# Will this change to a Trainium2 kernel pass its check?

The kernel runs 3 model parts in a row (lintf, moonenc, read2) on the 8 cores of one Trainium2 chip. It is written with Tile and Bass and kept as a source tree under src/, which a build step joins into one file. The check builds it, runs it in the instruction-level simulator with the race detector on, and compares the outputs with a reference. The source before the change passes.

## The change

~~~diff
--- a/src/lintf/program.py
+++ b/src/lintf/program.py
@@ -66,7 +66,8 @@
     start(K)
     spin(4, 15)
     heads(K, spin)
-    spin(5, 12)
+    fill.window(K, WINDOWS[0])
+    spin(4, 3)
     merge.sums(K)
     spin(5, 10)
     merge.normed(K)
@@ -75,7 +76,8 @@
     tables(K)
     moonenc.prepare(K)
     K.act.preload_act_table(AF.Gelu_apprx_tanh)
-    spin(4, 15)
+    spin(4, 12)
+    fill.wait_all(K, K.pe, WINDOWS[0].stop)
     mlp.up(K, 0)
     mlp.up(K, 1)
     for i in (0, 1):
@@ -92,7 +94,7 @@
     K.act.preload_act_table(AF.Exp)
     mlp.bias(K)
     mlp.total(K, 0)
-    fill.window(K, WINDOWS[0])
+    fill.window(K, WINDOWS[1])
     for p in (1, 2, 3):
         mlp.total(K, p)
     mlp.result(K)
--- a/src/moonenc/program.py
+++ b/src/moonenc/program.py
@@ -19,7 +19,7 @@
     K.pool.sem_inc(T.vec, 1)
     for e in (K.pe, K.act, K.dve):
         e.wait_ge(T.vec, 6)
-    fill.wait_all(K, K.pe, WINDOWS[0].stop)
+    fill.wait_all(K, K.pe, WINDOWS[1].stop)
     for l in range(2):
         x = M.x0
         if l == 0:
@@ -34,7 +34,7 @@
             late.window(K, LC.LATE_WINDOWS[0])
             spin(4, 2)
         else:
-            fill.window(K, WINDOWS[2])
+            fill.window(K, WINDOWS[3])
             spin(4, 1)
         normed.turned(K, M.hT, C.GAIN + 2 * l, 0, T.peA, T.acA, T.dvA, l * C.PE_A, l * C.AC_A, l * C.DV_A, rows=3)
         spin(4, 2)
@@ -42,26 +42,26 @@
         project.turn_by_position(K, l)
         if l == 0:
             late.window(K, LC.LATE_WINDOWS[1])
-            spin(0, 6)
+            spin(0, 3)
             late.send(K, 0)
             late.wait_all(K, K.pe, LC.LATE_WINDOWS[1].stop)
         else:
             fill.free(K)
-            fill.window(K, WINDOWS[3])
-            fill.wait_all(K, K.pe, WINDOWS[3].stop)
+            fill.window(K, WINDOWS[4])
+            fill.wait_all(K, K.pe, WINDOWS[4].stop)
             K.pe.wait_ge(T.acC, C.AC_C)
         attend.run(K, l)
         if l == 0:
             late.window(K, LC.LATE_WINDOWS[2])
-            fill.window(K, WINDOWS[1])
-            mlp.merge(K, l, lambda: (late.window(K, LC.LATE_WINDOWS[3]), spin(0, 5), fill.wait_all(K, K.pe, WINDOWS[1].stop)))
+            fill.window(K, WINDOWS[2])
+            mlp.merge(K, l, lambda: (late.window(K, LC.LATE_WINDOWS[3]), spin(0, 5), fill.wait_all(K, K.pe, WINDOWS[2].stop)))
             late.send(K, 1)
             late.wait_all(K, K.pe, 12)
         else:
             late.total(K, 1)
             spin(0, 3)
-            mlp.merge(K, l, lambda: (fill.window(K, WINDOWS[4]), spin(0, 2), K.pe.wait_ge(K.lm.y, 3)))
-            fill.wait_all(K, K.pe, WINDOWS[4].stop)
+            mlp.merge(K, l, lambda: (fill.window(K, WINDOWS[5]), spin(0, 3), K.pe.wait_ge(K.lm.y, 3)))
+            fill.wait_all(K, K.pe, WINDOWS[5].stop)
         mlp.hidden(K, l)
         mlp.second(K, l)
 
--- a/src/order.py
+++ b/src/order.py
@@ -1,15 +1,15 @@
 EARLY = ("l.g_a", "l.b_a", "l.g_m", "l.b_m", "l.b_mup", "m.g_a0", "m.g_m0", "m.g_a1", "m.g_m1")
 FIRST = (
     "l.x0", "l.x1", "l.x2", "l.x3", "l.b_k", "l.b_q", "l.b_v", "l.wk", "l.wq", "l.x4", "l.wv", "l.x5",
-    "l.b_o", "l.wo0", "l.wo1", "l.wu0", "l.wu1", "l.wd", "l.b_mdown", "m.b_dn",
+    "l.b_o", "l.wo0", "l.wo1", "l.wu0", "l.wu1", "l.wd", "r.tab0", "l.b_mdown", "m.b_dn",
 )
 OWN = ("l.xo", "m.cos", "m.sin")
 REST = (
     ("lm", "land_mix", 16), ("lm", "out_mix", 16), "m.up00", "m.up01", "m.b_up0",
-    ("lm", "land_h3", 16), ("lm", "out_h", 64), "r.tab0", "m.wq0", "m.wk0", "m.wv0",
-    ("lm", "land_p3", 16), ("lm", "out_p", 64), "m.wo0", "r.tab1",
+    ("lm", "land_h3", 16), ("lm", "out_h", 64), "r.tab1", "m.wq0", "m.wk0", "m.wv0",
+    ("lm", "land_p3", 16), ("lm", "out_p", 64), "m.wo0", "r.tab2",
     ("mm", "land_qkv0", 16), ("mm", "out_qkv0", 32), "m.dn00", "m.dn01", "m.wq1", "m.wk1", "m.wv1",
-    ("mm", "land_mix0", 16), ("mm", "out_mix0", 16), "r.tab2", "r.tab3",
+    ("mm", "land_mix0", 16), ("mm", "out_mix0", 16), "r.tab3",
     ("mm", "peC", 3), "m.wo1", ("mm", "peC", 8), "m.up10", "m.up11", "m.b_up1",
     ("mm", "land_qkv1", 16), ("mm", "out_qkv1", 32), "m.dn10", "m.dn11", "r.g_m", "r.g_out", "r.tab4",
     ("mm", "land_mix1", 16), ("mm", "out_mix1", 16), "r.gate", "r.up", "r.wd", "r.tab5",
--- a/src/read2/config.py
+++ b/src/read2/config.py
@@ -2,16 +2,17 @@
 KB, KP = 6, 96
 GROUPS, TILES = 6, 8
 HALF = 288
-SLOT = (1, 2, 3, 0, 4, 5)
+SLOT = (2, 1, 3, 0, 4, 5)
 _WINDOWS = (
+    ((5, "act"), (6, "dve"), (5, "act"), (6, "dve")),
     ((5, "act"), (6, "dve"), (5, "act")),
-    ((2, "act"), (3, "dve"), (2, "act")),
+    ((2, "dve"),),
     ((5, "act"), (6, "act")),
-    ((5, "act"), (7, "act"), (6, "act"), (5, "dve"), (7, "dve"), (6, "dve")),
-    ((5, "act"), (7, "act"), (6, "act"), (5, "act")),
+    ((5, "act"), (7, "act"), (6, "act"), (5, "dve"), (7, "dve")),
+    ((5, "act"), (7, "act")),
     ((5, "act"), (7, "act"), (6, "act"), (4, "dve"), (5, "dve"), (7, "dve")),
     ((6, "act"), (7, "dve"), (6, "act")),
-    ((6, "act"), (7, "act"), (4, "dve")),
+    ((6, "act"), (7, "act"), (4, "dve"), (5, "dve")),
 )
 _BLOCKS = [(g, b) for g in range(6) for b in range(4)]
 UNITS = _BLOCKS[:12] + [(0, 4), (1, 4), (2, 4)] + _BLOCKS[12:16] + [(3, 4)] + _BLOCKS[16:20] + [(4, 4)] + _BLOCKS[20:] + [(5, 4)]
--- a/src/read2/program.py
+++ b/src/read2/program.py
@@ -6,16 +6,16 @@
         warm.spin(K.pe, K.c.ident, banks.bank(K.pairs, 3), count)
     K.dve.wait_ge(K.mm.dvC, 15)
     mlp.enter(K)
-    fill.window(K, WINDOWS[5])
+    fill.window(K, WINDOWS[6])
     spin(3)
     mlp.hidden(K)
     spin(4)
     mlp.partial(K)
-    fill.window(K, WINDOWS[6])
+    fill.window(K, WINDOWS[7])
     mlp.residual(K)
     spin(5)
     mlp.total(K)
-    fill.window(K, WINDOWS[7])
+    fill.window(K, WINDOWS[8])
     spin(5)
 def leave(K):
     readout.run(K)
~~~

## Review

The diff adds a fill.window call in the front of src/lintf/program.py, between heads and merge.sums, and shifts each WINDOWS index after it. This look reads that file from line 1 to line 80: which instructions, waits and banks stand around the new window and the new fill.wait_all?

~~~text
$ cat -n src/lintf/program.py | sed -n '1,80p'
1	from src.common import banks, exchange, warm
2	from src.common.names import AF
3	from src.lintf import merge, mix, mlp, norm1, project
4	from src.moonenc import program as moonenc
5	from src.moonenc.project import tables
6	from src.read2 import fill
7	from src.read2.config import WINDOWS
8	def start(K):
9	    K.c.make(K.pool, K.made)
10	    K.pool.memset(K.l.va[:], 1.0).then_inc(K.made, 1)
11	    K.pool.memset(K.l.state[:], 0.0).then_inc(K.made, 1)
12	    exchange.credit(K.pool, K.lm.ready, K.lm.out_ready)
13	    K.c.picker(K.nc, K.made)
14	    K.pe.wait_ge(K.made, 3)
15	def heads(K, spin):
16	    norm1.rows(K)
17	    norm1.turns(K, 0)
18	    norm1.columns(K)
19	    spin(4, 3)
20	    norm1.turns(K, 1)
21	    merge.columns(K)
22	    spin(4, 2)
23	    norm1.turns(K, 2)
24	    spin(4, 5)
25	    norm1.out(K, 0, K.act, range(6))
26	    project.sums(K, 0, "kqv")
27	    project.elu_act(K, 0)
28	    project.elu_dve(K, 0, "k")
29	    for i in range(3, 6):
30	        norm1.turns(K, i)
31	    spin(7, 3)
32	    norm1.out(K, 1, K.dve, range(4, 8))
33	    norm1.out(K, 1, K.act, range(4))
34	    project.v_out(K, 0)
35	    project.elu_dve(K, 0, "q")
36	    def between():
37	        mix.turned_k(K, 0)
38	        mix.scores(K, 0)
39	    project.sums(K, 1, "kq", between)
40	    for h in range(2):
41	        mix.masked(K, 0, h)
42	    project.elu_act(K, 1)
43	    mix.states(K, 0)
44	    project.sums(K, 1, "v")
45	    project.v_out(K, 1)
46	    for s in "kq":
47	        project.elu_dve(K, 1, s)
48	    mix.scores(K, 1)
49	    mix.turned_k(K, 1)
50	    mix.outputs(K, 0)
51	    for h in range(2):
52	        mix.masked(K, 1, h)
53	    mix.states(K, 1)
54	    mix.divided(K, 0)
55	    spin(7, 1)
56	    mix.outputs(K, 1)
57	    mix.divided(K, 1)
58	    mix.turned(K, 0)
59	    merge.residual(K)
60	    spin(5, 2)
61	    mix.turned(K, 1)
62	    mix.send(K)
63	def run(K):
64	    def spin(bank, count):
65	        warm.spin(K.pe, K.c.ident, banks.bank(K.pairs, bank), count)
66	    start(K)
67	    spin(4, 15)
68	    heads(K, spin)
69	    spin(5, 12)
70	    merge.sums(K)
71	    spin(5, 10)
72	    merge.normed(K)
73	    merge.turned(K)
74	    merge.spread(K)
75	    tables(K)
76	    moonenc.prepare(K)
77	    K.act.preload_act_table(AF.Gelu_apprx_tanh)
78	    spin(4, 15)
79	    mlp.up(K, 0)
80	    mlp.up(K, 1)
~~~

Those lines showed the new window coming right after mix.turned(K, 1) and mix.send at lines 61-62, before merge.sums at line 70; of the banks they showed those of the spins, not those of the window. The diff calls fill.window and fill.wait_all, from src/read2/fill.py by the import at line 6. How does this module use banks, semaphores and counts for each unit?

~~~text
$ grep -rnE '.*' src/read2/fill.py
1:from src.common import banks, gaps, mm
2:from src.common.names import AF, P
3:from src.common.stream import RING
4:from src.read2 import config as C
5:from src.order import N
6:def wait_all(K, engine, units):
7:    engine.wait_ge(K.rm.fd, gaps.count(C.FILL, units, "dve"))
8:    engine.wait_ge(K.rm.fa, gaps.count(C.FILL, units, "act"))
9:def free(K):
10:    K.pool.wait_ge(K.lm.out_b, 16 * 2)
11:    K.pool.sem_inc(K.mm.vec, 1)
12:    for e in (K.act, K.dve):
13:        e.wait_ge(K.mm.vec, 7)
14:def turns(K, units):
15:    pe, R = K.pe, K.r
16:    for u in units:
17:        g, b = C.UNITS[u]
18:        for w in gaps.before(C.FILL, u):
19:            by = C.FILL[w][1]
20:            pe.wait_ge(K.rm.fd if by == "dve" else K.rm.fa, gaps.count(C.FILL, w + 1, by))
21:        load = N[f"r.tab{g}"]
22:        pe.wait_ge(K.ring[load % RING], 16 * (load // RING + 1))
23:        out = banks.half(K.pairs, C.FILL[u][0])
24:        if b < 4:
25:            pairs = [(out[:, t * P : (t + 1) * P], R.tab[:, g * C.TILES + t, b * P : (b + 1) * P]) for t in range(C.TILES)]
26:        else:
27:            pairs = [(out[64 * (t // 4) : 64 * (t // 4) + 64, (t % 4) * P : (t % 4 + 1) * P], R.tab[:, g * C.TILES + t, 512:]) for t in range(C.TILES)]
28:        mm.turn(pe, K.c.ident, pairs).then_inc(K.rm.fp, 1)
29:def out(K, units, engine):
30:    R = K.r
31:    for u in units:
32:        if C.FILL[u][1] != engine:
33:            continue
34:        g, b = C.UNITS[u]
35:        src = banks.half(K.pairs, C.FILL[u][0])
36:        dst, src = (R.tabT[:, C.SLOT[g], b, :], src) if b < 4 else (R.tab4[:, g, :], src[:, :512])
37:        if engine == "dve":
38:            K.dve.wait_ge(K.rm.fp, u + 1)
39:            K.dve.tensor_copy(dst, src).then_inc(K.rm.fd, 1)
40:        else:
(46 lines in all)
~~~

fill.py lines 18-28 showed the PE waiting for the earlier units that gaps.before names and for one ring count of r.tab{g}, then turning into banks.half; lines 36-39 showed SLOT[g] choosing the place in tabT. The diff changes SLOT and _WINDOWS in src/read2/config.py: how are FILL, WINDOWS and the memory places derived there?

~~~text
$ grep -rnE '.*' src/read2/config.py
1:D, WIDE, EXTRA, HID, OWN, EPS = 576, 416, 160, 192, 16, 1e-6
2:KB, KP = 6, 96
3:GROUPS, TILES = 6, 8
4:HALF = 288
5:SLOT = (1, 2, 3, 0, 4, 5)
6:_WINDOWS = (
7:    ((5, "act"), (6, "dve"), (5, "act")),
8:    ((2, "act"), (3, "dve"), (2, "act")),
9:    ((5, "act"), (6, "act")),
10:    ((5, "act"), (7, "act"), (6, "act"), (5, "dve"), (7, "dve"), (6, "dve")),
11:    ((5, "act"), (7, "act"), (6, "act"), (5, "act")),
12:    ((5, "act"), (7, "act"), (6, "act"), (4, "dve"), (5, "dve"), (7, "dve")),
13:    ((6, "act"), (7, "dve"), (6, "act")),
14:    ((6, "act"), (7, "act"), (4, "dve")),
15:)
16:_BLOCKS = [(g, b) for g in range(6) for b in range(4)]
17:UNITS = _BLOCKS[:12] + [(0, 4), (1, 4), (2, 4)] + _BLOCKS[12:16] + [(3, 4)] + _BLOCKS[16:20] + [(4, 4)] + _BLOCKS[20:] + [(5, 4)]
18:FILL = sum(_WINDOWS, ())
19:_ENDS = [sum(map(len, _WINDOWS[: n + 1])) for n in range(len(_WINDOWS))]
20:WINDOWS = [range(end - len(w), end) for w, end in zip(_WINDOWS, _ENDS)]
~~~

fill.py lines 1-5 name the helper modules banks, gaps, mm and stream of src/common; their contents are not shown yet. This look searches src/ for tabT, tab4, the r.tab loads and R.tab: where is the destination of the early copies placed?

~~~text
$ grep -rnE 'tabT|tab4|r\.tab|R\.tab|"tab"|\bSLOT\b|\.half\(|def (half|bank|before|count)|RING\b' src
src/schedule.py:51:    both = [K.c.ident, K.r.h2A, K.r.rmsA, K.r.tab, K.r.tabT, K.r.tab4, *K.pairs]
src/common/banks.py:4:def bank(pairs, k):
src/common/banks.py:6:def half(pairs, k):
src/common/stream.py:1:RING = 16
src/common/stream.py:3:    return [tc.alloc_semaphore(f"load{k}") for k in range(RING)]
src/common/stream.py:11:        if n >= RING:
src/common/stream.py:12:            queue.wait_ge(K.ring[n % RING], 16 * (n // RING))
src/common/stream.py:13:        queue.dma_start(*loads[name]).then_inc(K.ring[n % RING], 16)
src/common/gaps.py:1:def count(table, units, engine):
src/common/gaps.py:3:def before(table, u):
src/order.py:9:    ("lm", "land_h3", 16), ("lm", "out_h", 64), "r.tab0", "m.wq0", "m.wk0", "m.wv0",
src/order.py:10:    ("lm", "land_p3", 16), ("lm", "out_p", 64), "m.wo0", "r.tab1",
src/order.py:12:    ("mm", "land_mix0", 16), ("mm", "out_mix0", 16), "r.tab2", "r.tab3",
src/order.py:14:    ("mm", "land_qkv1", 16), ("mm", "out_qkv1", 32), "m.dn10", "m.dn11", "r.g_m", "r.g_out", "r.tab4",
src/order.py:15:    ("mm", "land_mix1", 16), ("mm", "out_mix1", 16), "r.gate", "r.up", "r.wd", "r.tab5",
src/moonenc/mlp.py:3:from src.common.stream import RING
src/moonenc/mlp.py:9:    K.pe.wait_ge(K.ring[n % RING], 16 * (n // RING + 1))
src/moonenc/mlp.py:31:        out = banks.half(K.pairs, 6 * n)
src/moonenc/mlp.py:34:        src, dst = banks.half(K.pairs, 6 * n)[: C.KP, : 2 * C.OWN], M.mT[:, 2 * n : 2 * n + 2, :].rearrange("p b t -> p (b t)")
src/moonenc/project.py:3:from src.common.stream import RING
src/moonenc/project.py:10:        pool.wait_ge(K.ring[N["m." + n] % RING], 16 * (N["m." + n] // RING + 1))
src/moonenc/project.py:23:        pe.wait_ge(K.ring[load % RING], 16 * (load // RING + 1))
src/moonenc/normed.py:31:        bank = banks.half(K.pairs, 2 * pair + n)
src/moonenc/normed.py:35:        bank = banks.half(K.pairs, 2 * pair + n)
src/moonenc/attend.py:8:    k0, k1, q0, q1 = (banks.half(K.pairs, n)[:52] for n in (4, 5, 7, 6))
src/moonenc/attend.py:48:    out = banks.half(K.pairs, 4 + i % 2)
src/moonenc/attend.py:52:    T, src, dst = K.mm, banks.half(K.pairs, 4 + i % 2)[:, :768], K.m.pT[:, i % 2].rearrange("p t q -> p (t q)")
src/read2/config.py:5:SLOT = (1, 2, 3, 0, 4, 5)
src/read2/readout.py:7:    a, b = (banks.half(K.pairs, n) for n in (2, 3))
src/read2/readout.py:25:            mm.chain(pe, out[n], [(R.h2T[:, b, :], R.tabT[:, C.SLOT[g], b, n * 512 : (n + 1) * 512])], start=b == 0, stop=False)
src/read2/readout.py:28:        last = mm.chain(pe, out[n], [(R.h2T[half, 4, :], R.tab4[half, g, :])], start=False)
src/read2/readout.py:57:    out = banks.half(K.pairs, 4 + g % 2)
src/read2/readout.py:82:        pairs = [(R.pT[:, g % 2, v, :], R.tab[:, g * C.TILES + v, n * C.HALF : (n + 1) * C.HALF]) for v in range(C.TILES)]
src/read2/mlp.py:3:from src.common.stream import RING
src/read2/mlp.py:8:    engine.wait_ge(K.ring[n % RING], 16 * (n // RING + 1))
src/read2/mlp.py:40:    turned = [banks.half(K.pairs, n)[: C.KP, :384] for n in range(2)]
src/read2/mlp.py:63:    out = banks.half(K.pairs, 3)[: C.KP, :256]
src/read2/plan.py:17:        self.tab = Zone(nc, "table", "r").put("tab", [P, GROUPS * TILES, D], BF)
src/read2/plan.py:19:        self.tabT = Zone(nc, "mlp", "r", span=span).put("tabT", [P, GROUPS, 4, 1024], BF)
src/read2/plan.py:21:        self.tab4 = z.put("tab4", [P, GROUPS, 512], BF)
(70 lines in all)
~~~

src/read2/plan.py line 19 places tabT in Zone "mlp" with a span, line 17 tab in Zone "table", while config.py lines 17-20 give the unit numbering. SLOT 2 for group 0 replaces SLOT 1. Which offsets, spans and other tensors share those zones, so who lies at slots 1 and 2 of tabT?

~~~text
$ grep -rnE 'Zone|\.put\(|\.over\(|span|_ZONES|ZONES|^[A-Z_]+ *=.*(KB|[0-9]{4})|"(mlp|table)"' src
src/common/arena.py:1:ZONES = {}
src/common/arena.py:2:BASE = 16512
src/common/arena.py:6:        ZONES[name] = (at, size)
src/common/arena.py:8:_lay([("const", 6656), ("turnw", 37440), ("table", 55296), ("read", 13120),
src/common/arena.py:9:      ("wo", 16384), ("mlp", 16384), ("qkv", 8192), ("x", 12288), ("norm", 12288), ("hid", 6144), ("keep", 28256)])
src/common/arena.py:10:END = max(a + n for a, n in ZONES.values())
src/common/arena.py:11:class Zone:
src/common/arena.py:12:    def __init__(self, nc, zone, layer, span=None):
src/common/arena.py:13:        self.nc, self.layer, (self.start, self.size) = nc, layer, ZONES[zone]
src/common/arena.py:14:        self.size = span or self.size
src/common/consts.py:2:from src.common.arena import Zone
src/common/consts.py:6:        z = Zone(nc, "const", "c")
src/common/consts.py:7:        self.ident = z.put("ident", [P, P], BF)
src/common/consts.py:8:        self.ident1 = z.put("ident1", [97, 96], BF)
src/common/consts.py:9:        self.mask = z.put("mask", [P, P], BF)
src/common/consts.py:10:        self.pick = z.put("pick", [P, 176], BF)
src/common/consts.py:11:        self.ones = z.put("ones", [P, P], BF)
src/common/consts.py:12:        self.half = z.put("half", [P, 1], F32)
src/common/consts.py:13:        self.vec = z.put("vec", [P, 1024], BF)
src/common/consts.py:14:        self.cols = z.put("cols", [P, 64], F32)
src/common/consts.py:15:        self.rows = z.put("rows", [P, 1024], BF)
src/common/consts.py:16:        self.turn_raw = z.put("turn_raw", [96, 2, 16], BF)
src/common/consts.py:17:        self.turn = z.put("turn", [96, 2, 2, 16], F32)
src/moonenc/config.py:3:HID = 1664
src/moonenc/config.py:4:SCALE = 0.138675049
src/moonenc/plan.py:1:from src.common.arena import Zone
src/moonenc/plan.py:6:        z = Zone(nc, "turnw", "m")
src/moonenc/plan.py:7:        self.w = {n: z.put("w" + n, [KP, KB, D], BF) for n in "qkvo"}
src/moonenc/plan.py:8:        self.up = z.put("up", [KP + 1, KB, HID], BF)
src/moonenc/plan.py:9:        self.dn = z.put("dn", [P, HB, D], BF)
src/moonenc/plan.py:10:        z = Zone(nc, "wo", "m")
src/moonenc/plan.py:11:        self.qkvA = z.put("qkvA", [P, 6, 156], BF, at=12288)
src/moonenc/plan.py:12:        self.mixA = z.put("mixA", [OWN, 8, 52], BF)
src/moonenc/plan.py:13:        late = z.put("hi1", [OWN, D], BF, at=8448), z.put("lo1", [OWN, D], BF)
src/moonenc/plan.py:14:        z = Zone(nc, "keep", "m", span=21696)
src/moonenc/plan.py:16:        self.x = z.put("x", [OWN, D], F32)
src/moonenc/plan.py:17:        self.xh = z.put("xh", [OWN, D], BF)
src/moonenc/plan.py:18:        self.hT = z.put("hT", [KP, KB, OWN], BF)
src/moonenc/plan.py:19:        self.hM = z.put("hM", [KP + 1, KB, OWN], BF)
src/moonenc/plan.py:20:        self.qkv = z.put("qkv", [OWN, 8, 3, 52], BF)
(139 lines in all)
~~~

The tabT grep pointed to src/common/banks.py lines 4-6 for bank and half and to src/common/gaps.py for before and count, used by fill.py lines 7, 18 and 23. Which physical banks does half(k) take, and which earlier units does the PE wait for?

~~~text
$ grep -rnE . src/common
src/common/mm.py:1:def chain(pe, out, pairs, start=True, stop=True):
src/common/mm.py:2:    pairs = list(pairs)
src/common/mm.py:3:    for n, (lhsT, rhs) in enumerate(pairs):
src/common/mm.py:4:        last = pe.matmul(out, lhsT, rhs, start=start and n == 0, stop=stop and n == len(pairs) - 1, skip_group_check=True)
src/common/mm.py:5:    return last
src/common/mm.py:6:def turn(pe, ident, pairs):
src/common/mm.py:7:    for out, src in pairs:
src/common/mm.py:8:        rows = src.shape[0]
src/common/mm.py:9:        last = pe.transpose(out, src, ident[:rows, :rows])
src/common/mm.py:10:    return last
src/common/norm.py:1:from src.common.names import AF, OP
src/common/norm.py:2:def moments(dve, st, x, width, chunk=512):
src/common/norm.py:3:    for n, at in enumerate(range(0, width, chunk)):
src/common/norm.py:4:        last = dve.bn_stats(st[:, n, :], x[:, at : min(at + chunk, width)])
src/common/norm.py:5:    return last
src/common/norm.py:6:def inverse(pool, out, var, half):
src/common/norm.py:7:    return pool.tensor_tensor(out, var, half, OP.pow)
src/common/norm.py:8:def center(dve, out, x, mean, rstd):
src/common/norm.py:9:    return dve.tensor_scalar(out, x, mean, rstd, OP.subtract, OP.mult)
src/common/norm.py:10:def minus(dve, out, mean, rstd):
src/common/norm.py:11:    return dve.scalar_tensor_tensor(out, mean, -1.0, rstd, OP.mult, OP.mult)
src/common/norm.py:12:def center_act(act, out, x, nmr, rstd):
src/common/norm.py:13:    return act.activation(out, x, AF.Identity, bias=nmr, scale=rstd)
src/common/warm.py:1:from src.common.names import P
src/common/warm.py:2:def spin(pe, ident, bank, count):
src/common/warm.py:3:    out = bank.rearrange("p (n c) -> p n c", c=P)
src/common/warm.py:4:    rhs = ident[:].unsqueeze(1).to_broadcast([P, 4, P])
src/common/warm.py:5:    for _ in range(count):
src/common/warm.py:6:        pe.matmul(out, ident[:], rhs, start=True, stop=True)
src/common/arena.py:1:ZONES = {}
src/common/arena.py:2:BASE = 16512
src/common/arena.py:3:def _lay(sizes):
src/common/arena.py:4:    at = BASE
src/common/arena.py:5:    for name, size in sizes:
src/common/arena.py:6:        ZONES[name] = (at, size)
src/common/arena.py:7:        at += size
src/common/arena.py:8:_lay([("const", 6656), ("turnw", 37440), ("table", 55296), ("read", 13120),
src/common/arena.py:9:      ("wo", 16384), ("mlp", 16384), ("qkv", 8192), ("x", 12288), ("norm", 12288), ("hid", 6144), ("keep", 28256)])
src/common/arena.py:10:END = max(a + n for a, n in ZONES.values())
src/common/arena.py:11:class Zone:
(144 lines in all)
~~~

arena.py lines 8-9 put mlp (16384), qkv (8192), x and norm in sequence; each tabT slot is 4*1024*2 = 8192 bytes, so slot 2 is the qkv zone and slot 1 the upper half of mlp. src/common/banks.py lay past the shown lines. Which src/lintf tensors lie in qkv and table, where r.tab0 and slot 2 now arrive early?

~~~text
$ grep -rnE 'Zone\(|put\(' src/lintf
src/lintf/plan.py:6:            return Zone(nc, name, "l")
src/lintf/plan.py:7:        self.x = zone("x").put("x", [P, 6, 1024], BF)
src/lintf/plan.py:8:        self.xh = zone("hid").put("xh", [P, 3, 1024], BF)
src/lintf/plan.py:9:        self.hT = zone("norm").put("hT", [P, 8, 768], BF)
src/lintf/plan.py:11:        self.wq, self.wk, self.wv = (z.put(n, [P, 8, P], BF) for n in ("wq", "wk", "wv"))
src/lintf/plan.py:12:        self.wo = zone("wo").put("wo", [P, 8, 1024], BF)
src/lintf/plan.py:14:        self.wd = z.put("wd", [P, 4, 1024], BF)
src/lintf/plan.py:15:        self.wu = z.put("wu", [P, 8, 512], BF)
src/lintf/plan.py:16:        self.h2A = zone("x").put("h2A", [P, 6144], BF)
src/lintf/plan.py:17:        self.got = zone("norm").put("got", [P, 6, 1024], BF)
src/lintf/plan.py:18:        self.hid = zone("hid").put("hid", [P, 4, 768], BF)
src/lintf/plan.py:19:        self.part = zone("wo").put("part", [P, 6, 1024], BF)
src/lintf/plan.py:21:        self.qT = z.put("qT", [P, 768], BF)
src/lintf/plan.py:22:        self.kT = z.put("kT", [P, 768], BF)
src/lintf/plan.py:23:        self.e = z.put("e", [P, 2, 384], F32)
src/lintf/plan.py:24:        self.xh2 = z.put("xh2", [96, 1024], BF, at=3072)
src/lintf/plan.py:26:        self.ktok = z.put("ktok", [P, 5, P], BF)
src/lintf/plan.py:27:        self.va = z.put("va", [P, 6, 2, 65], BF)
src/lintf/plan.py:28:        self.A = z.put("A", [P, 2, 6, P], BF)
src/lintf/plan.py:29:        self.state = z.put("state", [P, 5, 130], BF)
src/lintf/plan.py:30:        self.mix = z.put("mix", [P, 6, P], BF)
src/lintf/plan.py:31:        self.mixT = z.put("mixT", [P, 8, 6, 16], BF)
src/lintf/plan.py:32:        self.mixA = z.put("mixA", [P, 8, 96], BF)
src/lintf/plan.py:33:        self.xo = z.put("xo", [97, 1024], BF)
src/lintf/plan.py:34:        self.h2 = z.put("h2", [P, 6, 8, 16], BF)
src/lintf/plan.py:36:        self.x2 = z.put("x2", [96, 1024], F32)
src/lintf/plan.py:37:        self.y = z.put("y", [96, 1024], BF)
src/lintf/plan.py:38:        self.st = z.put("st", [P, 2, 2, 6], F32)
src/lintf/plan.py:39:        self.mv = z.put("mv", [P, 6, 2], F32)
src/lintf/plan.py:40:        self.rstd = z.put("rstd", [P, 6], F32)
src/lintf/plan.py:41:        self.nmr = z.put("nmr", [P, 3], F32)
src/lintf/plan.py:42:        self.den = z.put("den", [P, 6, 2], F32)
~~~

plan.py lines 7 and 16 put l.x and h2A in zone x; zone lines 10, 13 and 20 stayed unseen. By config.py line 17 units 8 and 9 are (2,0) and (2,1), slot 3, the start of x; the new WINDOWS[3] copies them before fill.free. What does lm.out_b guard, who uses h2A, and which zones and banks do the unseen lines name?

~~~text
$ grep -rnE 'out_b\b|h2A|\bz = zone|return .*pairs|L\.x\[|K\.l\.x\b|land_b\b|def window|fill\.window|R\.got|L\.got' src
src/schedule.py:51:    both = [K.c.ident, K.r.h2A, K.r.rmsA, K.r.tab, K.r.tabT, K.r.tab4, *K.pairs]
src/common/banks.py:5:    return pairs[k // 2][:, k % 2, :]
src/common/banks.py:7:    return pairs[k // 2][:, k % 2, :].bitcast(BF)
src/moonenc/mlp.py:97:    in_two(K, 1, (K.mm.acC, C.AC_C), (K.lm.out_b, 16 * 2))
src/moonenc/program.py:37:            fill.window(K, WINDOWS[2])
src/moonenc/program.py:50:            fill.window(K, WINDOWS[3])
src/moonenc/program.py:56:            fill.window(K, WINDOWS[1])
src/moonenc/program.py:63:            mlp.merge(K, l, lambda: (fill.window(K, WINDOWS[4]), spin(0, 2), K.pe.wait_ge(K.lm.y, 3)))
src/read2/readout.py:8:    x = R.h2A
src/read2/mlp.py:104:    exchange.gather(pool, R.h2A[:], R.h2[:], T.land_h2, T.sent, "R r c -> S (R r) c")
src/read2/plan.py:13:        self.h2A = z.put("h2A", [P, D], BF)
src/read2/fill.py:10:    K.pool.wait_ge(K.lm.out_b, 16 * 2)
src/read2/fill.py:43:def window(K, units):
src/read2/program.py:9:    fill.window(K, WINDOWS[5])
src/read2/program.py:14:    fill.window(K, WINDOWS[6])
src/read2/program.py:18:    fill.window(K, WINDOWS[7])
src/lintf/norm1.py:17:    norm.moments(dve, L.st[:, i % 2], L.x[:, i, :], C.D).then_inc(M.dv1, 1)
src/lintf/norm1.py:36:            norm.center_act(act, L.xh[:, i, :], L.x[:, i, :], L.nmr[:, i : i + 1], rstd).then_inc(M.ac1, 1)
src/lintf/norm1.py:40:            norm.center(dve, L.xh[:, i % 3, :], L.x[:, i, :], mean, rstd).then_inc(M.dv1, 1)
src/lintf/mlp.py:14:    rows = L.h2A[:, 1024 * i : 1024 * (i + n)].rearrange("p (s i j r) -> p j i s r", s=8, i=n, j=8)
src/lintf/mlp.py:52:    dst, src = L.got[:, i : i + n, : C.NEXT], L.part[:, i : i + n, : C.NEXT]
src/lintf/mlp.py:66:    pairs = [(K.c.pick[:, 80 - 16 * i : 176 - 16 * i], L.got[:, i, : C.NEXT]) for i in range(i0, i0 + n)]
src/lintf/merge.py:78:        dst = L.h2A[:, 1024 * i : 1024 * (i + n)].rearrange("p (s f) -> p s f", s=8)
src/lintf/plan.py:10:        z = zone("qkv")
src/lintf/plan.py:13:        z = zone("mlp")
src/lintf/plan.py:16:        self.h2A = zone("x").put("h2A", [P, 6144], BF)
src/lintf/plan.py:20:        z = zone("keep")
src/lintf/plan.py:43:NAMES = ("pe1", "ac1", "dv1", "po1", "pe2", "ac2", "dv2", "pe3", "ac3", "dv3", "po3", "up", "hid", "dn", "pd", "pa", "sm", "bp", "bd", "ba", "bs", "y", "ready", "out_ready", "out_mix", "out_h", "out_p", "out_b")
src/lintf/late.py:6:def window(K, units):
src/lintf/late.py:28:    exchange.scatter(pool, L.got[:, tiles, at], L.part[:, tiles, at], mark, M.out_b, "R (S r) i c -> S (R r) i c", r=16)
src/lintf/late.py:36:        pairs = [(c.ones[row, :96], c.rows[row, at])] + [(c.pick[:, 80 - 16 * i : 176 - 16 * i], L.got[:, i, at]) for i in range(6)]
src/lintf/loads.py:15:    out = {f"l.x{i}": (L.x[:, i, :], x[i * P : (i + 1) * P, :]) for i in range(C.TILES)}
src/lintf/program.py:95:    fill.window(K, WINDOWS[0])
~~~

out_b counts late.send out of L.part (zone wo) at late.py line 28, so fill.free names no reader of h2A in zone x; h2A's writers and readers are merge.py line 78 and lintf/mlp.py line 14. banks.py lines 5-7: half(k) and bank(k) are the same physical bank. Which banks, waits and queue order does merge.py have while units 2 and 3 may still sit in banks 5 and 6?

~~~text
$ cat -n src/lintf/merge.py | sed -n '1,80p'
1	from src.common import banks, exchange, mm, norm, vectors
2	from src.common.names import AF, OP
3	from src.common.stream import RING
4	from src.lintf import config as C
5	from src.lintf import mix
6	from src.moonenc import config as MC
7	from src.order import N
8	def residual(K):
9	    pe, L = K.pe, K.l
10	    pe.wait_ge(K.lm.ac2, mix.AC["states"][1])
11	    for n in ("xo", "b_o"):
12	        pe.wait_ge(K.ring[N["l." + n] % RING], 16 * (N["l." + n] // RING + 1))
13	    for n in range(2):
14	        mm.chain(pe, banks.bank(K.pairs, n)[:96, :], [(K.c.ident1[:], L.xo[:, 512 * n : 512 * n + 512])], stop=False)
15	def columns(K):
16	    pe, act, c = K.pe, K.act, K.c
17	    pe.wait_ge(K.vec, 2)
18	    for n in ("l.b_mup", "m.g_a0", "m.g_m0", "m.g_a1", "m.g_m1"):
19	        pe.wait_ge(K.ring[N[n] % RING], 16 * (N[n] // RING + 1))
20	    up, gains = banks.half(K.pairs, 6)[:, :8], banks.half(K.pairs, 7)[: MC.KP, :16]
21	    vectors.turn(pe, c, up, C.VEC_UP, 1, 512, 4)
22	    vectors.turn(pe, c, gains, MC.VEC, 4, MC.D, MC.KB).then_inc(K.vec, 1)
23	    act.wait_ge(K.vec, 3)
24	    vectors.out(act, c.cols[:, C.B_UP : C.B_UP + 4], up, 1, 4).then_inc(K.vec, 1)
25	    vectors.out(act, c.cols[: MC.KP, MC.GAIN : MC.GAIN + 16], gains, 4, MC.KB).then_inc(K.vec, 1)
26	def sums(K):
27	    pe, L, M = K.pe, K.l, K.lm
28	    pe.wait_ge(M.land_mix, 16)
29	    for n in ("wo0", "wo1"):
30	        pe.wait_ge(K.ring[N["l." + n] % RING], 16 * (N["l." + n] // RING + 1))
31	    for n in range(2):
32	        at = slice(512 * n, 512 * n + 512)
33	        mm.chain(pe, banks.bank(K.pairs, n)[:96, :], [(L.mixA[:, r, :], L.wo[:, r, at]) for r in range(8)], start=False).then_inc(M.pe3, 1)
34	def normed(K):
35	    dve, act, pool, L, M = K.dve, K.act, K.pool, K.l, K.lm
36	    half = [banks.bank(K.pairs, n)[:96, :] for n in range(2)]
37	    st, mv, rstd, nmr = L.st[:96, 0], L.mv[:96, 0], L.rstd[:96, 0:1], L.nmr[:96, 0:1]
38	    for n in range(2):
39	        dve.wait_ge(M.pe3, 1 + n)
40	        last = norm.moments(dve, st[:, n : n + 1], half[n], 512)
41	    last.then_inc(M.dv3, 1)
42	    dve.wait_ge(M.dv3, 1)
43	    dve.bn_aggr(mv, st).then_inc(M.dv3, 1)
44	    dve.wait_ge(M.dv3, 2)
45	    dve.tensor_scalar(mv[:, 1:2], mv[:, 1:2], C.EPS, None, OP.add).then_inc(M.dv3, 1)
46	    pool.wait_ge(M.dv3, 3)
47	    norm.inverse(pool, rstd, mv[:, 1:2], K.c.half[:96]).then_inc(M.po3, 1)
48	    dve.wait_ge(M.po3, 1)
49	    norm.minus(dve, nmr, mv[:, 0:1], rstd).then_inc(M.dv3, 1)
50	    norm.center(dve, L.xh2[:, :512], half[0], mv[:, 0:1], rstd).then_inc(M.dv3, 1)
51	    act.wait_ge(M.dv3, 4)
52	    norm.center_act(act, L.xh2[:, 512:], half[1], nmr, rstd).then_inc(M.ac3, 1)
53	def turned(K):
54	    pe, act, dve, L, M, c = K.pe, K.act, K.dve, K.l, K.lm, K.c.cols
55	    pe.wait_ge(M.dv3, 5)
56	    pe.wait_ge(M.ac3, 1)
57	    x = L.xh2[:].rearrange("p (c j) -> p j c", j=8)
58	    for n, blocks in enumerate((range(5), range(5, 8))):
59	        out = banks.half(K.pairs, 2 + n)
60	        mm.turn(pe, K.c.ident, [(out[:, (j % 5) * 96 : (j % 5 + 1) * 96], x[:, j, :]) for j in blocks]).then_inc(M.pe3, 1)
61	    dve.wait_ge(M.pe3, 3)
62	    act.wait_ge(M.pe3, 4)
63	    for j in range(8):
64	        src = banks.half(K.pairs, 2 + j // 5)[:, (j % 5) * 96 : (j % 5 + 1) * 96].rearrange("p (i r) -> p i r", r=16)
65	        gain, bias = c[:, C.G_M[j] : C.G_M[j] + 1], c[:, C.B_M[j] : C.B_M[j] + 1]
66	        if j < 5:
67	            dve.tensor_scalar(L.h2[:, :, j, :], src, gain, bias, OP.mult, OP.add).then_inc(M.dv3, 1)
68	        else:
69	            act.activation(L.h2[:, :, j, :], src, AF.Identity, scale=gain, bias=bias).then_inc(M.ac3, 1)
70	    act.wait_ge(M.dv3, 5)
71	    for n in range(2):
72	        act.activation(L.x2[:, 512 * n : 512 * n + 512], banks.bank(K.pairs, n)[:96, :], AF.Copy).then_inc(M.ac3, 1)
73	def spread(K):
74	    pool, L, M = K.pool, K.l, K.lm
75	    pool.wait_ge(M.dv3, 10)
76	    pool.wait_ge(M.ac3, 4)
77	    for p, (i, n) in enumerate(C.PIECES):
78	        dst = L.h2A[:, 1024 * i : 1024 * (i + n)].rearrange("p (s f) -> p s f", s=8)
79	        src = L.h2[:, i : i + n].rearrange("p i j r -> p (i j r)")
80	        exchange.gather(pool, dst, src, getattr(M, f"land_h{p}"), M.out_h, "R p f -> S p R f")
~~~

merge.sums waits only on land_mix and two ring counts (lines 28-30); unit 2 lies in bank 5 for ACT, and spin(5, 10) follows on the PE, before fill.wait_all. That is one open hazard. src/schedule.py line 51 lists K.pairs, so Tile itself could order it: does schedule.py add dependencies between instructions, or only around the whole manual section?

~~~text
$ cat -n src/schedule.py | sed -n '1,75p'
1	from types import SimpleNamespace
2	from src import order
3	from src.common import banks, exchange, stream
4	from src.common.consts import Consts
5	from src.common.names import AF, BF
6	from src.lintf import loads as lintf_loads
7	from src.lintf import program as lintf
8	from src.lintf.plan import Marks as LintfMarks
9	from src.lintf.plan import Plan as LintfPlan
10	from src.moonenc import loads as moonenc_loads
11	from src.moonenc import program as moonenc
12	from src.moonenc.plan import Marks as MoonencMarks
13	from src.moonenc.plan import Plan as MoonencPlan
14	from src.read2 import fill
15	from src.read2 import loads as read2_loads
16	from src.read2 import program as read2
17	from src.read2.config import FILL
18	from src.read2.plan import Marks as Read2Marks
19	from src.read2.plan import Plan as Read2Plan
20	def setup(tc, ins):
21	    nc = tc.nc
22	    K = SimpleNamespace(tc=tc, nc=nc, pe=nc.tensor, act=nc.scalar, dve=nc.vector, pool=nc.gpsimd, sp=nc.sync)
23	    K.pairs, K.ring, K.c = banks.place(nc), stream.ring(tc), Consts(nc)
24	    K.made, K.vec, K.end, K.end2, K.gone, K.gone2 = (tc.alloc_semaphore(n) for n in ("made", "vec", "end", "end2", "gone", "gone2"))
25	    K.l, K.lm = LintfPlan(nc), LintfMarks(tc)
26	    K.m, K.mm = MoonencPlan(nc, K.l.y), MoonencMarks(tc)
27	    K.r, K.rm = Read2Plan(nc, K.m.y), Read2Marks(tc)
28	    K.ins = {n: {k[len(n) + 1 :]: v for k, v in ins.items() if k.startswith(n + "_")} for n in ("lintf", "moonenc", "read2")}
29	    return K
30	def weights(K):
31	    loads = lintf_loads.loads(K.l, K.c, K.ins["lintf"]) | moonenc_loads.loads(K.m, K.c, K.ins["moonenc"]) | read2_loads.loads(K.r, K.ins["read2"])
32	    stream.run(K.act, K, order.EARLY, order.N, loads)
33	    stream.run(K.sp, K, order.FIRST, order.N, loads)
34	    pid = K.sp.partition_id()
35	    loads |= lintf_loads.own(K.l, K.ins["lintf"], pid) | moonenc_loads.own(K.c, K.ins["moonenc"], pid)
36	    stream.run(K.sp, K, order.OWN + order.REST, order.N, loads)
37	def spread_results(K, y0, y1):
38	    K.pool.wait_ge(K.rm.land_h2, 16)
39	    exchange.gather(K.pool, y0[:, :, :], K.l.y[:], K.rm.land_y0, K.rm.sent, "R p f -> S R p f")
40	    exchange.gather(K.pool, y1[:, :, :], K.m.y[:], K.rm.land_y1, K.rm.sent, "R p f -> S R p f")
41	    K.sp.wait_ge(K.rm.land_y0, 16)
42	    K.sp.wait_ge(K.rm.land_y1, 16)
43	    K.sp.sem_inc(K.gone, 1)
44	def placed(K):
45	    own = [getattr(K.r, n) for n in K.r.READOUT]
46	    found = []
47	    for plan in (K.c, K.l, K.m, K.r):
48	        for v in vars(plan).values():
49	            found += v if isinstance(v, list) else list(v.values()) if isinstance(v, dict) else [v]
50	    found = [t for t in found if hasattr(t, "alloc_name") and all(t is not o for o in own)]
51	    both = [K.c.ident, K.r.h2A, K.r.rmsA, K.r.tab, K.r.tabT, K.r.tab4, *K.pairs]
52	    results = [K.l.y, K.m.y]
53	    layers = [t[:] for t in found + K.pairs if all(t is not y for y in results)]
54	    return layers, [t[:] for t in results], [t[:] for t in own + both if t is not K.r.finA]
55	def run(tc, ins, outs):
56	    K = setup(tc, ins)
57	    nc = tc.nc
58	    y = [nc.dram_tensor(f"y{n}_all", [8, 96, width], BF) for n, width in ((0, 1024), (1, 416))]
59	    layers, results, readout_only = placed(K)
60	    with tc.tile_critical(name="layers", done={(K.end, 1): layers, (K.gone, 1): [t[:, :, :] for t in y] + results}):
61	        K.act.preload_act_table(AF.Exp)
62	        weights(K)
63	        lintf.run(K)
64	        moonenc.run(K)
65	        read2.enter(K)
66	        fill.wait_all(K, K.pool, len(FILL))
67	        K.pool.sem_inc(K.end, 1)
68	        spread_results(K, *y)
69	    for n in range(2):
70	        nc.sync.dma_start(outs[n].rearrange("(i s r) c -> s i r c", s=8, r=16), y[n][:, :, :].rearrange("s (i r) c -> s i r c", r=16))
71	    tc.no_sync_barrier()
72	    with tc.tile_critical(name="readout", done={(K.end2, 1): readout_only, (K.gone2, 1): [K.r.finA[:]]}):
73	        read2.leave(K)
74	        K.sp.wait_ge(K.rm.land_fin, 16)
75	        K.sp.sem_inc(K.gone2, 1)
~~~

schedule.py lines 60-67 put lintf, moonenc and the fills in one tile_critical section with done=, and no line printed there orders the early copies against the PE's spin (the fill.wait_all of line 66 is Pool's, at the end), so banks inside it likely rest on hand-written semaphores. Still open: the last users of banks 5 and 6 before units 0 and 1, and what signals land_mix. Which banks, waits and increments do mix.py's turned, outputs, divided and send show?

~~~text
$ grep -rnE '^def |banks\.|wait_ge|exchange\.|then_inc\(M\.(pe2|ac2|dv2)' src/lintf/mix.py
9:def turned_k(K, g):
12:    out = banks.half(K.pairs, KTURN[g])
13:    pe.wait_ge(M.dv1, DONE[1]["k"] if g else 29)
15:        pe.wait_ge(M.dv2, 2)
16:    mm.turn(pe, K.c.ident, [(out[:, n * P : (n + 1) * P], L.kT[:, c * P : (c + 1) * P]) for n, c in enumerate(tiles)]).then_inc(M.pe2, 1)
17:    act.wait_ge(M.pe2, PE["k"][g])
19:    act.activation(dst, out[:, : len(tiles) * P], AF.Copy).then_inc(M.ac2, 1)
20:def scores(K, g):
22:    pe.wait_ge(M.dv1, DONE[g]["q"])
24:        pe.wait_ge(M.ac1, 14)
29:            out = banks.bank(K.pairs, SCORES[g][h])[:, i * P : (i + 1) * P]
32:                m.then_inc(M.pe2, 1)
33:def masked(K, g, h):
35:    dve.wait_ge(M.pe2, PE["scores"][g] + h)
36:    src = banks.bank(K.pairs, SCORES[g][h])[:, : 3 * P].rearrange("p (i t) -> p i t", t=P)
38:    dve.tensor_tensor(L.A[:, h, 3 * g : 3 * g + 3, :], src, mask, OP.mult).then_inc(M.dv2, 1)
39:def states(K, g):
42:    act.wait_ge(K.made, 11)
43:    pe.wait_ge(M.ac2, AC["k"][g])
44:    pe.wait_ge(M.ac1, V[g])
45:    pe.wait_ge(*((M.ac2, AC["states"][0]) if g else (M.ac1, 16)))
46:    acc = banks.bank(K.pairs, 1)
50:    last.then_inc(M.pe2, 1)
51:    act.wait_ge(M.pe2, PE["states"][g])
55:        act.activation(L.state[rows, slots[0] : slots[-1] + 1, cols], src[rows, :, cols], AF.Copy).then_inc(M.ac2, 1)
56:def outputs(K, g):
58:    pe.wait_ge(M.dv2, 2 * g + 2)
59:    pe.wait_ge(M.ac1, V[g])
62:        out = banks.bank(K.pairs, OUT[g])[:, (i % 3) * 130 : (i % 3 + 1) * 130]
66:            pe.wait_ge(M.ac2, AC["states"][g])
69:    last.then_inc(M.pe2, 1)
70:def divided(K, g):
72:    dve.wait_ge(M.pe2, PE["out"][g])
74:    out = banks.bank(K.pairs, OUT[g])[:, :390].rearrange("p (i h e) -> p i h e", i=3, h=2)
76:    dve.tensor_scalar(den, out[:, :, :, 64], 1e-6, None, OP.add).then_inc(M.dv2, 1)
77:    dve.wait_ge(M.dv2, 3 * g + 5)
78:    dve.reciprocal(den, den).then_inc(M.dv2, 1)
79:    dve.wait_ge(M.dv2, 3 * g + 6)
81:    dve.tensor_tensor(mix, out[:, :, :, 0:64], den.unsqueeze(3).to_broadcast([P, 3, 2, 64]), OP.mult).then_inc(M.dv2, 1)
82:def turned(K, g):
(49 lines in all)
~~~

mix.py showed masked and divided read their banks on DVE and outputs wait on earlier marks; the bank tables KTURN, SCORES, OUT and the body of send were not shown. Where do these tables place banks, which increments reach land_mix, and in which order does fill.window from line 43 of fill.py issue turns and copies?

~~~text
$ grep -rnE 'land_mix\b|^(KTURN|SCORES|OUT)|(turns|out)\(K, units|\bmixT\b|half\(K\.pairs, (4|5|6) ?\+|M\.fa\b|rm\.fa\b|spin\(5' src
src/order.py:8:    ("lm", "land_mix", 16), ("lm", "out_mix", 16), "m.up00", "m.up01", "m.b_up0",
src/moonenc/mlp.py:28:    pe.wait_ge(T.land_mix[l], 16)
src/moonenc/plan.py:49:        self.land_mix = [tc.alloc_semaphore(f"m_land_mix{l}", fresh=True) for l in range(2)]
src/moonenc/plan.py:50:        self.land_mix0, self.land_mix1 = self.land_mix
src/moonenc/attend.py:48:    out = banks.half(K.pairs, 4 + i % 2)
src/moonenc/attend.py:52:    T, src, dst = K.mm, banks.half(K.pairs, 4 + i % 2)[:, :768], K.m.pT[:, i % 2].rearrange("p t q -> p (t q)")
src/moonenc/attend.py:79:    exchange.scatter(pool, M.mixA[:], M.mix[:], T.land_mix[l], getattr(T, f"out_mix{l}"), "R (S r) i e -> S (i r) R e", r=16)
src/read2/readout.py:57:    out = banks.half(K.pairs, 4 + g % 2)
src/read2/fill.py:8:    engine.wait_ge(K.rm.fa, gaps.count(C.FILL, units, "act"))
src/read2/fill.py:14:def turns(K, units):
src/read2/fill.py:20:            pe.wait_ge(K.rm.fd if by == "dve" else K.rm.fa, gaps.count(C.FILL, w + 1, by))
src/read2/fill.py:29:def out(K, units, engine):
src/read2/fill.py:42:            K.act.activation(dst, src, AF.Copy).then_inc(K.rm.fa, 1)
src/read2/fill.py:44:    turns(K, units)
src/read2/fill.py:45:    out(K, units, "act")
src/read2/fill.py:46:    out(K, units, "dve")
src/read2/program.py:16:    spin(5)
src/read2/program.py:19:    spin(5)
src/lintf/mix.py:8:KTURN, SCORES, OUT, TURNED = (2, 0), ((3, 0), (4, 5)), (2, 6), (3, 7)
src/lintf/mix.py:88:    dst = L.mixT[:, :, 3 * g : 3 * g + 3, :].rearrange("p s i r -> p i s r")
src/lintf/mix.py:94:    exchange.scatter(pool, L.mixA[:], L.mixT[:].rearrange("p s i r -> p s (i r)"), M.land_mix, M.out_mix, "R p S f -> S p R f")
src/lintf/merge.py:28:    pe.wait_ge(M.land_mix, 16)
src/lintf/plan.py:31:        self.mixT = z.put("mixT", [P, 8, 6, 16], BF)
src/lintf/program.py:60:    spin(5, 2)
src/lintf/program.py:69:    spin(5, 12)
src/lintf/program.py:71:    spin(5, 10)
~~~

The tables showed TURNED (3, 7), OUT (2, 6), SCORES ((3, 0), (4, 5)); mix.send scatters mixT and signals land_mix (mix.py line 94); fill.window issues turns, ACT copies, then DVE copies (lines 44-46). No line read orders spin(5, 10) after the ACT copy of unit 2 from bank 5. What does the check report for the changed kernel?

## Verdict

1. The change puts units 0 to 3 in banks 5, 6, 5, 6 before merge.sums. half(k) and bank(k) are the same physical bank (banks.py lines 5-7).
2. Before, WINDOWS[0] stood at line 95 of lintf/program.py, after spin(5, 10) at line 71, so that spin met no fill unit.
3. Now ACT copies unit 2 from bank 5 (fill.py lines 35-42). The PE's fill gaps wait for earlier units; fill.wait_all comes later, before mlp.up. In between, merge.sums waits for land_mix and rings only (merge.py lines 28-30), and mix.send's scatter of mixT signals land_mix (mix.py line 94). Then spin(5, 10) writes bank 5 by matmul without any wait (warm.py lines 2-6). Nothing orders it after the ACT copy. Tile does not help: one tile_critical holds all this (schedule.py line 60). This weighs most and likely fires.
4. Slot 2 holds l.wq, l.wk, l.wv (plan.py lines 10-11); project.sums precedes the window on the PE, and fp orders the copies: likely safe.
5. Units 8 and 9 now precede fill.free; out_b guards the sends from L.part, not h2A in zone x: likely safe, other owners of x unread.
6. Open, weighed lower: the last readers of banks 5 and 6 before units 0 and 1 (bank 6 in divided(1)), and bank 5 in WINDOWS[8].

Forecast: data race.

## The check

~~~text
tile_stack_lintf_moonenc_read2.py: 41 modules, 1817 lines
E   concourse.bass_interp.WorkerRaceCondition: Worker process crashed during simulation: 1 (exit code 1), 2 (exit code 1), 3 (exit code 1), 4 (exit code 1), 5 (exit code 1), 6 (exit code 1), 7 (exit code 1), 8 (exit code 1)
E   Worker 1 raised bass_rust.PsumBankConflict: PSUM bank conflict (core 0): PE WRITE(pair2) and the earlier Activation READ(pair2) both use PSUM bank 5, partitions 0-31, and nothing orders them: the earlier instruction is Activation instruction #43 and engine PE is only synchronized with Activation instructions through #42. Two engines may not access one 2048-byte PSUM bank within the same 32-partition quadrant at the same time, reads included and whether or not their bytes overlap (here partitions 0-127 on Activation and 0-127 on PE): the bank is one single-ported RAM per partition and the hardware does not arbitrate. On trn2 the NEFF runs to completion and NRT reports TRAINIUM_NC_ERROR_TYPE_PSUM_COLLISION (NRT_EXEC_COMPLETED_WITH_ERR, code 1004), a colliding read can return corrupted data and a colliding Activation or DVE write is mostly dropped; measured for every pairing of a PE write, an Activation read or write and a DVE read or write in one block, clean across quadrants and across banks. Order the two with a semaphore wait, or put them on different banks. (neuron-cc's schedul
E   Prior Instruction I-880 : ACT Activation wait:S[r_fp]>=3 out=[dt.bfloat16@timed_kernel/r_tabT_181_set+10240:[[24576, 128], [1, 1024]]] in=[dt.bfloat16@pair2_set+1024:[[2048, 128], [1, 1024]], 0, 1, 0] func=ActivationFunctionType.Copy  update:S[r_fa]++1 layer=timed_kernel
E   Current Instruction I-907 :  PE Matmult out=[dt.float32@pair2_set+512:[[1024, 128], [1, 512]]] in=[dt.bfloat16@timed_kernel/c_ident_94_set:[[128, 128], [0, 4], [1, 128]], dt.bfloat16@timed_kernel/c_ident_94_set:[[128, 128], [1, 128]]] start_tensor_calc=True stop_tensor_calc=True tile_size=(128, 128) tile_position=(0, 0)  layer=timed_kernel
E   Prior READ AP: PhysicalAccessPattern(ap=[[2048, 128], [1, 1024]], offset=1024, dtype=dt.bfloat16, dynamic_ap_info=None, memref='pair2', memsetref='pair2_set', shape_register=None, bass_ap=None)
E   Current WRITE AP: PhysicalAccessPattern(ap=[[1024, 128], [1, 512]], offset=512, dtype=dt.float32, dynamic_ap_info=None, memref='pair2', memsetref='pair2_set', shape_register=None, bass_ap=None)
E   Prior Instruction Traceback:
E     File "test_sim_stack_lintf_moonenc_read2.py", line 1161, in test_tile_stack_lintf_moonenc_read2
E       _rtest()
E     File "test_sim_stack_lintf_moonenc_read2.py", line 867, in test_tile_stack_lintf_moonenc_read2
E       _ret = tile_stack_lintf_moonenc_read2_kernel(tc, ins, outs)
E     File "src/main.py:12, in tile_stack_lintf_moonenc_read2_kernel
E       schedule__run(tc, ins, outs)
E     File "src/schedule.py:63, in schedule__run
E       lintf_program__run(K)
E     File "src/lintf/program.py:69, in lintf_program__run
E       read2_fill__window(K, read2_config__WINDOWS[0])
E     File "src/read2/fill.py:45, in read2_fill__window
E       read2_fill__out(K, units, "act")
E     File "src/read2/fill.py:42, in read2_fill__out
E       K.act.activation(dst, src, common_names__AF.Copy).then_inc(K.rm.fa, 1)
E   Current Instruction Traceback:
E     File "test_sim_stack_lintf_moonenc_read2.py", line 1161, in test_tile_stack_lintf_moonenc_read2
E       _rtest()
E     File "test_sim_stack_lintf_moonenc_read2.py", line 867, in test_tile_stack_lintf_moonenc_read2
E       _ret = tile_stack_lintf_moonenc_read2_kernel(tc, ins, outs)
E     File "src/main.py:12, in tile_stack_lintf_moonenc_read2_kernel
E       schedule__run(tc, ins, outs)
E     File "src/schedule.py:63, in schedule__run
E       lintf_program__run(K)
E     File "src/lintf/program.py:72, in lintf_program__run
E       spin(5, 10)
E     File "src/lintf/program.py:65, in spin
E       common_warm__spin(K.pe, K.c.ident, common_banks__bank(K.pairs, bank), count)
E     File "src/common/warm.py:6, in common_warm__spin
E       pe.matmul(out, ident[:], rhs, start=True, stop=True)
E   (The other workers' errors are in this exception's `raised`, and on stderr.)
1 failed
~~~

## Finding the cause

The run named bank 5: ACT's unit 2 copy is instruction #43 and the PE's spin(5, 10) at line 72 knows ACT only through #42. Bank 4 already takes spin(4, 3) at line 70. Which functions between the window and fill.wait_all, tables and prepare among them, use banks?

~~~text
$ grep -rnE '^def |banks\.|spin\(' src/moonenc
src/moonenc/mlp.py:7:def wait_load(K, name):
src/moonenc/mlp.py:10:def in_two(K, n, *ready):
src/moonenc/mlp.py:18:def opened(K, n):
src/moonenc/mlp.py:21:def merge(K, l, meanwhile):
src/moonenc/mlp.py:24:    acc = banks.bank(K.pairs, 1)[: C.OWN, : C.D]
src/moonenc/mlp.py:31:        out = banks.half(K.pairs, 6 * n)
src/moonenc/mlp.py:34:        src, dst = banks.half(K.pairs, 6 * n)[: C.KP, : 2 * C.OWN], M.mT[:, 2 * n : 2 * n + 2, :].rearrange("p b t -> p (b t)")
src/moonenc/mlp.py:53:def hidden(K, l):
src/moonenc/mlp.py:57:    warm.spin(pe, K.c.ident, banks.bank(K.pairs, 6), 2)
src/moonenc/mlp.py:60:        acc = banks.bank(K.pairs, 4 + g)
src/moonenc/mlp.py:75:def second(K, l):
src/moonenc/mlp.py:77:    acc = banks.bank(K.pairs, C.SECOND[l])[: C.OWN, : C.D]
src/moonenc/mlp.py:94:def kept(K):
src/moonenc/mlp.py:96:    K.act.activation(K.m.x[:], banks.bank(K.pairs, C.SECOND[0])[: C.OWN, : C.D], AF.Copy).then_inc(K.mm.acC, 1)
src/moonenc/project.py:7:def tables(K):
src/moonenc/project.py:13:def scaled(K, l):
src/moonenc/project.py:19:def sums(K, l):
src/moonenc/project.py:24:        out = banks.bank(K.pairs, 2 + n)[: C.OWN, : C.D]
src/moonenc/project.py:30:def turn_by_position(K, l):
src/moonenc/project.py:39:    v = banks.bank(K.pairs, 4)[: C.OWN, : C.D].rearrange("p (h e) -> p h e", e=C.E)
src/moonenc/normed.py:4:def rows(K, x, dv, po, po0, dv0, ready):
src/moonenc/normed.py:16:def centered(K, x, dv, po, dv0):
src/moonenc/normed.py:27:def turned(K, out, gain, pair, pe, ac, dv, pe0, ac0, dv0, rows=4):
src/moonenc/normed.py:31:        bank = banks.half(K.pairs, 2 * pair + n)
src/moonenc/normed.py:35:        bank = banks.half(K.pairs, 2 * pair + n)
src/moonenc/normed.py:46:def wait_block(K, b, ac, dv, ac0, dv0):
src/moonenc/loads.py:3:def own(c, ins, pid):
src/moonenc/loads.py:9:def loads(M, c, ins):
src/moonenc/attend.py:4:def heads(K, l):
src/moonenc/attend.py:8:    k0, k1, q0, q1 = (banks.half(K.pairs, n)[:52] for n in (4, 5, 7, 6))
src/moonenc/attend.py:17:def moved(l, i):
src/moonenc/attend.py:20:def scores(K, l, i):
src/moonenc/attend.py:31:def row_max(K, l, i):
src/moonenc/attend.py:34:def weights(K, l, i):
src/moonenc/attend.py:41:def turned(K, l, i):
src/moonenc/attend.py:48:    out = banks.half(K.pairs, 4 + i % 2)
src/moonenc/attend.py:51:def out_of_psum(K, l, i):
src/moonenc/attend.py:52:    T, src, dst = K.mm, banks.half(K.pairs, 4 + i % 2)[:, :768], K.m.pT[:, i % 2].rearrange("p t q -> p (t q)")
src/moonenc/attend.py:61:def values(K, l, i):
src/moonenc/attend.py:68:    out = banks.bank(K.pairs, 6)[:, i * 52 : (i + 1) * 52]
(59 lines in all)
~~~

This look takes src/lintf/program.py, now changed, around the lines of the traceback, 69 and 72. What stands between the new window and the fill.wait_all, and which bank does each spin there name?

~~~text
$ cat -n src/lintf/program.py | sed -n '58,110p'
58	    mix.turned(K, 0)
59	    merge.residual(K)
60	    spin(5, 2)
61	    mix.turned(K, 1)
62	    mix.send(K)
63	def run(K):
64	    def spin(bank, count):
65	        warm.spin(K.pe, K.c.ident, banks.bank(K.pairs, bank), count)
66	    start(K)
67	    spin(4, 15)
68	    heads(K, spin)
69	    fill.window(K, WINDOWS[0])
70	    spin(4, 3)
71	    merge.sums(K)
72	    spin(5, 10)
73	    merge.normed(K)
74	    merge.turned(K)
75	    merge.spread(K)
76	    tables(K)
77	    moonenc.prepare(K)
78	    K.act.preload_act_table(AF.Gelu_apprx_tanh)
79	    spin(4, 12)
80	    fill.wait_all(K, K.pe, WINDOWS[0].stop)
81	    mlp.up(K, 0)
82	    mlp.up(K, 1)
83	    for i in (0, 1):
84	        mlp.down(K, i)
85	    mlp.send(K, 0)
86	    mlp.up(K, 2)
87	    mlp.up(K, 3)
88	    for i in (2, 3):
89	        mlp.down(K, i)
90	    mlp.send(K, 1)
91	    for i in (4, 5):
92	        mlp.down(K, i)
93	        mlp.send(K, i - 2)
94	    K.act.preload_act_table(AF.Exp)
95	    mlp.bias(K)
96	    mlp.total(K, 0)
97	    fill.window(K, WINDOWS[1])
98	    for p in (1, 2, 3):
99	        mlp.total(K, p)
100	    mlp.result(K)
~~~

Those lines showed spin(5, 10) as the only bank 5 spin from line 69 to line 80, and the moonenc grep had printed no bank line in project.tables; no line of prepare's body is printed yet. Before a patch, the zone question for units 8 and 9 stays open: which plans place tensors in zones x, qkv or table besides the lintf plan?

~~~text
$ grep -rnE 'Zone\(nc|zone\(' src
src/common/consts.py:6:        z = Zone(nc, "const", "c")
src/moonenc/plan.py:6:        z = Zone(nc, "turnw", "m")
src/moonenc/plan.py:10:        z = Zone(nc, "wo", "m")
src/moonenc/plan.py:14:        z = Zone(nc, "keep", "m", span=21696)
src/read2/plan.py:7:        z = Zone(nc, "read", "r")
src/read2/plan.py:17:        self.tab = Zone(nc, "table", "r").put("tab", [P, GROUPS * TILES, D], BF)
src/read2/plan.py:19:        self.tabT = Zone(nc, "mlp", "r", span=span).put("tabT", [P, GROUPS, 4, 1024], BF)
src/read2/plan.py:20:        z = Zone(nc, "wo", "r")
src/read2/plan.py:25:        z = Zone(nc, "turnw", "r")
src/lintf/plan.py:5:        def zone(name):
src/lintf/plan.py:6:            return Zone(nc, name, "l")
src/lintf/plan.py:7:        self.x = zone("x").put("x", [P, 6, 1024], BF)
src/lintf/plan.py:8:        self.xh = zone("hid").put("xh", [P, 3, 1024], BF)
src/lintf/plan.py:9:        self.hT = zone("norm").put("hT", [P, 8, 768], BF)
src/lintf/plan.py:10:        z = zone("qkv")
src/lintf/plan.py:12:        self.wo = zone("wo").put("wo", [P, 8, 1024], BF)
src/lintf/plan.py:13:        z = zone("mlp")
src/lintf/plan.py:16:        self.h2A = zone("x").put("h2A", [P, 6144], BF)
src/lintf/plan.py:17:        self.got = zone("norm").put("got", [P, 6, 1024], BF)
src/lintf/plan.py:18:        self.hid = zone("hid").put("hid", [P, 4, 768], BF)
src/lintf/plan.py:19:        self.part = zone("wo").put("part", [P, 6, 1024], BF)
src/lintf/plan.py:20:        z = zone("keep")
~~~

The moonenc grep printed no line of program.py, so prepare's body is not shown. This look takes src/moonenc/program.py, changed by the diff, from its start: does prepare put any instruction on the PE or on bank 4 or 5, and where does fill.free now stand?

~~~text
$ cat -n src/moonenc/program.py | sed -n '1,70p'
1	from src.common import banks, warm
2	from src.lintf import config as LC
3	from src.lintf import late
4	from src.moonenc import attend, mlp, normed, project
5	from src.moonenc import config as C
6	from src.read2 import fill
7	from src.read2.config import WINDOWS
8	def prepare(K):
9	    K.pool.memset(K.m.hM[96:, 3, :], 1.0).then_inc(K.mm.vec, 1)
10	    for n, t in enumerate((K.m.qT, K.m.kT)):
11	        K.pool.wait_ge(K.mm.vec, 3 + n)
12	        K.pool.memset(t[:], 0.0).then_inc(K.mm.vec, 1)
13	def run(K):
14	    M, T = K.m, K.mm
15	    def spin(bank, count):
16	        warm.spin(K.pe, K.c.ident, banks.bank(K.pairs, bank), count)
17	    for n, sends in (("ready", 1), ("mix", 1), ("h", 4), ("p", 4)):
18	        K.pool.wait_ge(getattr(K.lm, "out_" + n), 16 * sends)
19	    K.pool.sem_inc(T.vec, 1)
20	    for e in (K.pe, K.act, K.dve):
21	        e.wait_ge(T.vec, 6)
22	    fill.wait_all(K, K.pe, WINDOWS[1].stop)
23	    for l in range(2):
24	        x = M.x0
25	        if l == 0:
26	            K.dve.wait_ge(K.lm.y, 1)
27	        else:
28	            x = banks.bank(K.pairs, C.SECOND[0])[: C.OWN, : C.D]
29	        normed.centered(K, x, T.dvA, T.poA, l * C.DV_A)
30	        project.scaled(K, l)
31	        if l:
32	            mlp.kept(K)
33	        if l == 0:
34	            late.window(K, LC.LATE_WINDOWS[0])
35	            spin(4, 2)
36	        else:
37	            fill.window(K, WINDOWS[3])
38	            spin(4, 1)
39	        normed.turned(K, M.hT, C.GAIN + 2 * l, 0, T.peA, T.acA, T.dvA, l * C.PE_A, l * C.AC_A, l * C.DV_A, rows=3)
40	        spin(4, 2)
41	        project.sums(K, l)
42	        project.turn_by_position(K, l)
43	        if l == 0:
44	            late.window(K, LC.LATE_WINDOWS[1])
45	            spin(0, 3)
46	            late.send(K, 0)
47	            late.wait_all(K, K.pe, LC.LATE_WINDOWS[1].stop)
48	        else:
49	            fill.free(K)
50	            fill.window(K, WINDOWS[4])
51	            fill.wait_all(K, K.pe, WINDOWS[4].stop)
52	            K.pe.wait_ge(T.acC, C.AC_C)
53	        attend.run(K, l)
54	        if l == 0:
55	            late.window(K, LC.LATE_WINDOWS[2])
56	            fill.window(K, WINDOWS[2])
57	            mlp.merge(K, l, lambda: (late.window(K, LC.LATE_WINDOWS[3]), spin(0, 5), fill.wait_all(K, K.pe, WINDOWS[2].stop)))
58	            late.send(K, 1)
59	            late.wait_all(K, K.pe, 12)
60	        else:
61	            late.total(K, 1)
62	            spin(0, 3)
63	            mlp.merge(K, l, lambda: (fill.window(K, WINDOWS[5]), spin(0, 3), K.pe.wait_ge(K.lm.y, 3)))
64	            fill.wait_all(K, K.pe, WINDOWS[5].stop)
65	        mlp.hidden(K, l)
66	        mlp.second(K, l)
~~~

mix.py's bank tables put SCORES in 3 and 0 for group 0 and in 4 and 5 for group 1, OUT in 2 and 6, TURNED in 3 and 7; the body of turned was not printed. This look reads it: does the PE wait for the DVE readers of banks 4, 5 and 6 before the window and a bank 4 spin?

~~~text
$ cat -n src/lintf/mix.py | sed -n '54,95p'
54	        rows, cols = slice(64 * h, 64 * h + 64), slice(65 * h, 65 * h + 65)
55	        act.activation(L.state[rows, slots[0] : slots[-1] + 1, cols], src[rows, :, cols], AF.Copy).then_inc(M.ac2, 1)
56	def outputs(K, g):
57	    pe, L, M = K.pe, K.l, K.lm
58	    pe.wait_ge(M.dv2, 2 * g + 2)
59	    pe.wait_ge(M.ac1, V[g])
60	    for i in range(3 * g, 3 * g + 3):
61	        tok = slice(i * P, (i + 1) * P)
62	        out = banks.bank(K.pairs, OUT[g])[:, (i % 3) * 130 : (i % 3 + 1) * 130]
63	        for h in range(2):
64	            last = mm.chain(pe, out[:, 65 * h : 65 * h + 65], [(L.A[:, h, i, :], L.va[:, i, h, :])], start=h == 0, stop=i == 0)
65	        if i in (1, 4):
66	            pe.wait_ge(M.ac2, AC["states"][g])
67	        if i:
68	            last = mm.chain(pe, out, [(L.qT[:, tok], L.state[:, i - 1, :])], start=False)
69	    last.then_inc(M.pe2, 1)
70	def divided(K, g):
71	    dve, L, M = K.dve, K.l, K.lm
72	    dve.wait_ge(M.pe2, PE["out"][g])
73	    tiles = slice(3 * g, 3 * g + 3)
74	    out = banks.bank(K.pairs, OUT[g])[:, :390].rearrange("p (i h e) -> p i h e", i=3, h=2)
75	    den = L.den[:, tiles, :]
76	    dve.tensor_scalar(den, out[:, :, :, 64], 1e-6, None, OP.add).then_inc(M.dv2, 1)
77	    dve.wait_ge(M.dv2, 3 * g + 5)
78	    dve.reciprocal(den, den).then_inc(M.dv2, 1)
79	    dve.wait_ge(M.dv2, 3 * g + 6)
80	    mix = L.mix[:, tiles, :].rearrange("p i (h e) -> p i h e", h=2)
81	    dve.tensor_tensor(mix, out[:, :, :, 0:64], den.unsqueeze(3).to_broadcast([P, 3, 2, 64]), OP.mult).then_inc(M.dv2, 1)
82	def turned(K, g):
83	    pe, act, L, M = K.pe, K.act, K.l, K.lm
84	    pe.wait_ge(M.dv2, 3 * g + 7)
85	    out = banks.half(K.pairs, TURNED[g])
86	    mm.turn(pe, K.c.ident, [(out[:, n * P : (n + 1) * P], L.mix[:, 3 * g + n, :]) for n in range(3)]).then_inc(M.pe2, 1)
87	    act.wait_ge(M.pe2, PE["turned"][g])
88	    dst = L.mixT[:, :, 3 * g : 3 * g + 3, :].rearrange("p s i r -> p i s r")
89	    act.activation(dst, out[:, : 3 * P].rearrange("p (i s r) -> p i s r", i=3, r=16), AF.Copy).then_inc(M.ac2, 1)
90	def send(K):
91	    pool, L, M = K.pool, K.l, K.lm
92	    pool.wait_ge(M.ready, 16)
93	    pool.wait_ge(M.ac2, AC["turned"][1])
94	    exchange.scatter(pool, L.mixA[:], L.mixT[:].rearrange("p s i r -> p s (i r)"), M.land_mix, M.out_mix, "R p S f -> S p R f")
~~~

project.tables put no bank in the lines printed and moonenc.prepare works on pool alone (program.py lines 8-12); zones x, qkv and table hold no moonenc tensor. mix.outputs(1) waits for dv2 at 4 (line 58) before the PE goes on, likely covering bank 4's readers. Does the kernel pass with the spin in bank 4?

The message names a PE write and an earlier ACT read, both in PSUM bank 5: ACT's copy of unit 2 (fp at 3, from fill.window at src/lintf/program.py line 69) and the matmul of spin(5, 10) at line 72. The change put WINDOWS[0] at line 69, ahead of that spin; units 0 and 2 lie in bank 5. The PE goes from the turns through spin(4, 3) and merge.sums, which waits only on land_mix and the wo rings (merge.py lines 28-30), straight into spin(5, 10). mix.send waits for ac2 of turned(1), before the window, so land_mix does not cover unit 2. fill.wait_all stands at line 80, after the spin. The PE's last wait on fa is that of unit 2 for unit 0, hence instruction #42, while unit 2 is #43.

~~~diff
--- a/src/lintf/program.py
+++ b/src/lintf/program.py
@@ -69,7 +69,7 @@
     fill.window(K, WINDOWS[0])
     spin(4, 3)
     merge.sums(K)
-    spin(5, 10)
+    spin(4, 10)
     merge.normed(K)
     merge.turned(K)
     merge.spread(K)
~~~

The kernel likely passes: the ten matmuls go to bank 4, which spin(4, 3) and spin(4, 12) already use around them, and units 2 and 3 stay untouched in banks 5 and 6 until fill.wait_all. The window keeps its early place.

~~~text
tile_stack_lintf_moonenc_read2.py: 41 modules, 1817 lines
Relative error of output 0 in the simulator: 3.095e-03
Relative error of output 1 in the simulator: 3.558e-03
Relative error of output 2 in the simulator: 9.160e-03
1 passed
~~~

## Why

The change put fill.window(K, WINDOWS[0]) at line 69 of src/lintf/program.py, ahead of merge.sums and spin(5, 10). Units 0 and 2 of that window lie in PSUM bank 5, and ACT copies both out. After the window, merge.sums makes the PE wait for land_mix and the loads of wo0 and wo1, while fill.wait_all comes after the spin. The first run reported a PsumBankConflict in bank 5: the PE was synchronized with ACT through #42, while unit 2's copy was #43. Changing that one spin to bank 4, with the window left in place, passed.

The spin after merge.sums collided when its bank still held a fill unit whose copy the PE had not waited for; it held when no fill unit had used that bank yet, as before the change and with bank 4.

Read before the verdict: src/lintf/program.py:1-80, src/lintf/merge.py:1-80, src/schedule.py:1-75.
